# Will this change to a Trainium2 kernel pass its check?

The kernel runs 4 model parts in a row (lintf, samvit, mingru, tinystar) on the 8 cores of one Trainium2 chip. It is written with Tile and Bass and kept as a source tree under src/, which a build step joins into one file. The check builds it, runs it in the instruction-level simulator with the race detector on, and compares the outputs with a reference. The source before the change passes.

## The change

~~~diff
--- a/src/lintf/mlp.py
+++ b/src/lintf/mlp.py
@@ -48,10 +48,11 @@
     def gelu(self):
         for bank, tiles, m in self.ups:
             self.hid += gelu(self.p, self.p.t("l.rest"), self.p.bank[bank], tiles, self.p.t("l.cols"), C.BIAS_UP, m)
-    def down(self, half):
+    def down(self, quarter):
         p, part = self.p, self.p.bank[PARTS[1]]
-        steps = [(p.t("l.rest")[:, j, :], p.t("l.down")[:, j, :], self.hid[j], p.stream.mark(f"l.down{half}")) for j in range(4 * half, 4 * half + 4)]
-        return chain(p, part.ap, steps, None if half else part.free, part="next" if half else "first")
+        tiles = range(2 * quarter, 2 * quarter + 2)
+        steps = [(p.t("l.rest")[:, j, :], p.t("l.down")[:, j, :], self.hid[j], p.stream.mark(f"l.down{j // 4}")) for j in tiles]
+        return chain(p, part.ap, steps, None if quarter else part.free, part="next" if quarter else "first")
 def stage(p, x1, gap, behind):
     t, bank = p.t, p.bank[RESIDUAL]
     spin(p, 2, 2)
--- a/src/mingru/windows.py
+++ b/src/mingru/windows.py
@@ -13,16 +13,17 @@
     t, cols = p.t, p.t("m.cols")
     m = columns(p, cols[:, 0 : C.SHIFTED], [(t("m.tall"), [slice(0, 128)]), (t("m.wide"), FOUR)], 2, p.stream.mark("m.vec"), p.act)
     return p.pool.after(m).tensor_scalar(cols[:, C.SHIFTED : C.SHIFTED + 1], cols[:, C.BIAS_F : C.BIAS_F + 1], C.SHIFT, 0.5, ALU.add, ALU.mult)
-def stage(p, folds, ready, halves):
+def stage(p, folds, ready, halves, gap):
     t, bank = p.t, p.bank[0]
     out = view(bank, 4, C.ROWS)
     for k, s in enumerate(FOUR):
         lane = p.pe.after(folds, halves, bank.free)
         m = (lane if k == 3 else lane.quiet).matmul(out[:, k, :], t("s.halves0")[:, s], t("m.fold")[:, 0 : C.ROWS], start=True, stop=True)
+    gap()
     bank.free = x = p.dve.after(m).tensor_copy(t("m.xq"), out)
     sq = p.dve.after(x).tensor_tensor(t("m.sq"), t("m.xq"), t("m.xq"), ALU.mult)
     gain = t("m.cols")[:, C.GAIN_A : C.GAIN_A + 8 : 2]
-    return rms_norm(p, t("m.piece"), t("m.xq"), t("m.sq"), gain, (t("m.xg"), t("m.root")), C.EPS, p.bank[1], [sq, ready])
+    return rms_norm(p, t("m.piece"), t("m.xq"), t("m.sq"), gain, (t("m.xg"), t("m.root")), C.EPS, p.bank[2], [sq, ready])
 def rows(p, tails):
     t, fold, low, high = p.t, p.t("m.fold"), p.bank[2], p.bank[3]
     a = chain(p, low.ap[:N, :], [(fold, t("s.halves0"))], low.free)
--- a/src/schedule.py
+++ b/src/schedule.py
@@ -67,22 +67,23 @@
             halves, tails = s_mlp.stage(p, heads, rest)
             p.stream.through("m.wo", after=halves.here)
             ready = m_windows.ahead(p)
-            piece = m_windows.stage(p, folds, ready, halves.there)
+            piece = m_windows.stage(p, folds, ready, halves.there, lambda: rest.down(0))
+            rest.down(1)
             p.act.engine.preload_act_table(FN.Silu)
             pieces = exchange.gather(p, "pieces", t("m.pieces"), t("m.piece").rearrange("p k r -> p (k r)"), piece)
             p.stream.through("m.up", after=pieces.here)
             y1 = m_windows.rows(p, tails.there)
             t_query.ahead(p)
             p.dve.after(p.stream.mark("t.vec")).tensor_scalar(t("t.eighth"), t("t.rows")[0:2, :], 0.125, None, ALU.mult)
-            rest.down(0)
-            t_keys.turn(p, range(0, 5), (4, 5, 6, 7))
+            rest.down(2)
+            t_keys.turn(p, range(0, 4), (6, 7))
             g = m_scan.stage(p, pieces, ready)
             norm.roots(p)
             trail = exchange.scatter(p, "trail", t("m.gT"), t("m.g"), g)
             p.stream.through("m.down", after=trail.here)
             m_mlp.early(p, y1)
-            part = rest.down(1)
-            t_keys.turn(p, range(5, 12), (3, 4, 5, 6))
+            part = rest.down(3)
+            t_keys.turn(p, range(4, 12), (3, 4, 2))
             t_query.empty(p)
             y2, q1 = m_mlp.stage(p, trail, lambda: l_mlp.share(p, 1, side, part))
             norm.roots(p)
--- a/src/tinystar/attend.py
+++ b/src/tinystar/attend.py
@@ -57,18 +57,18 @@
 def stage(p, q, k, hT, gap):
     groups = range(C.GROUPS)
     raw = [scores(p, g, q, k) for g in groups]
-    v = new_rows(p, hT)
-    gap()
-    new = new_values(p, v)
     tops = [highest(p, g, raw[g]) for g in groups]
     marks = [raised(p, g, tops[g]) for g in groups]
-    kept = [keep_values(p, part) for part in new]
+    v = new_rows(p, hT)
     by_keys = [weights(p, 0, marks[0])]
     for g in groups:
         if g < 2:
             by_keys.append(weights(p, g + 1, marks[g + 1]))
         values(p, g, by_keys[g], None, range(5))
+        if g == 0:
+            kept = [keep_values(p, part) for part in new_values(p, v)]
     for g in groups:
         m = values(p, g, None, kept, (5,))
+    gap()
     return collected(p, m, p.dve.after(marks[-1]).reciprocal(p.t("t.inv"), p.t("t.tot")))
 
--- a/src/tinystar/keys.py
+++ b/src/tinystar/keys.py
@@ -1,16 +1,17 @@
 from src.common.turn import bf16
 def turn(p, seqs, banks):
-    t = p.t
-    ready = double(p, seqs)
-    for n, b in enumerate(seqs):
-        bank = p.bank[banks[n % len(banks)]]
-        dst = bf16(bank)[:, 0:384]
-        for i in range(3):
-            lane = p.pe.after(ready, p.stream.mark(f"t.kn{b // 4}"), bank.free)
-            src = t("t.kn")[:, b, 2 * i : 2 * i + 2, :].rearrange("p j e -> p (j e)")
-            m = (lane if i == 2 else lane.quiet).transpose(dst[:, i * 128 : i * 128 + 128], src, t("ident"))
-        out = t("t.kT")[:, b, :, :].rearrange("p i n -> p (i n)")
-        bank.free = p.dve.after(m).tensor_copy(out, dst) if n % 2 else p.act.after(m).copy(out, dst)
+    t, ready = p.t, double(p, seqs)
+    for n in range(0, len(seqs), 2):
+        pair = seqs[n : n + 2]
+        bank = p.bank[banks[n // 2 % len(banks)]]
+        dst = bf16(bank)[:, 0 : 384 * len(pair)]
+        for c, b in enumerate(pair):
+            for i in range(3):
+                lane = p.pe.after(ready, p.stream.mark(f"t.kn{b // 4}"), bank.free)
+                src, at = t("t.kn")[:, b, 2 * i : 2 * i + 2, :].rearrange("p j e -> p (j e)"), 384 * c + 128 * i
+                m = (lane if b == pair[-1] and i == 2 else lane.quiet).transpose(dst[:, at : at + 128], src, t("ident"))
+        out = t("t.kT")[:, pair[0] : pair[-1] + 1, :, :].rearrange("p b i n -> p (b i n)")
+        bank.free = p.dve.after(m).tensor_copy(out, dst) if n // 2 % 2 else p.act.after(m).copy(out, dst)
 def double(p, seqs):
     t, s = p.t, slice(seqs[0], seqs[-1] + 1)
     landed = p.stream.mark(*[f"t.kn{m}" for m in range(seqs[0] // 4, seqs[-1] // 4 + 1)])
~~~

## Review

The change moves matmul chains, bank choices and key transposes across engine order, so the schedule decides who precedes whom. The question is what src/schedule.py runs, in which order, and which stages lie between the moved calls.

~~~text
$ cat -n src/schedule.py | sed -n '1,80p'
1	from contextlib import ExitStack
2	from src.common import consts, exchange, norm, outputs, slots, warm
3	from src.common.isa import ALU, FN
4	from src.common.program import Program
5	from src.lintf import attend as l_attend
6	from src.lintf import loads as l_loads
7	from src.lintf import mix as l_mix
8	from src.lintf import mlp as l_mlp
9	from src.lintf import plan as l_plan
10	from src.mingru import config as m_config
11	from src.mingru import loads as m_loads
12	from src.mingru import mlp as m_mlp
13	from src.mingru import plan as m_plan
14	from src.mingru import scan as m_scan
15	from src.mingru import windows as m_windows
16	from src.samvit import attend as s_attend
17	from src.samvit import loads as s_loads
18	from src.samvit import mlp as s_mlp
19	from src.samvit import plan as s_plan
20	from src.samvit import scores as s_scores
21	from src.tinystar import attend as t_attend
22	from src.tinystar import keys as t_keys
23	from src.tinystar import loads as t_loads
24	from src.tinystar import mlp as t_mlp
25	from src.tinystar import plan as t_plan
26	from src.tinystar import query as t_query
27	from src.tinystar import total as t_total
28	PLAN = [*consts.PLAN, *slots.PLAN, *l_plan.PLAN, *s_plan.PLAN, *m_plan.PLAN, *t_plan.PLAN]
29	def fill(p, core):
30	    s_small, s_weights = s_loads.batches(p, core)
31	    m_small, gates, m_wo, m_mlp_weights = m_loads.batches(p)
32	    t_small, keys, values, t_first, t_late = t_loads.batches(p, core)
33	    for small in (s_small, m_small, t_small):
34	        p.stream.park(small)
35	    for batches in (s_weights, gates, keys, m_wo, m_mlp_weights, t_first, values, t_late):
36	        p.stream.add(batches)
37	def run(tc, ins, outs):
38	    with ExitStack() as stack, tc.manual_schedule():
39	        p = Program(tc, ins, outs, PLAN, stack)
40	        t, nc = p.t, p.nc
41	        p.stream.add(l_loads.batches(p))
42	        side = nc.vector.snap(nc.vector.partition_id() // 4)
43	        p.gathered = slots.gathered(p)
44	        with p.section("stack"):
45	            p.stream.through("l.rows2")
46	            core = nc.sync.partition_id()
47	            fill(p, core)
48	            norm.roots(p)
49	            consts.make(p)
50	            nc.gpsimd.remote_dma_hostgen_rebase()
51	            k, mine = l_attend.stage(p)
52	            states = exchange.gather(p, "states", t("l.states"), t("l.mine").rearrange("p j f -> p (j f)"), mine)
53	            s_attend.empty(p)
54	            p.stream.unpark("s.vec", "s.rows")
55	            p.stream.through("l.down1", after=states.here)
56	            part, rest = l_mlp.stage(p, l_mix.stage(p, k, states), lambda: s_attend.ahead(p), lambda: s_attend.prepare(p))
57	            norm.roots(p)
58	            send = l_mlp.share(p, 0, side, part)
59	            (rows,) = exchange.swap(p, send)
60	            p.stream.through("s.up2", after=rows.here)
61	            qk, v = s_attend.stage(p, l_mlp.output(p, 0, [rows.there, send[-1]]))
62	            folds = m_windows.prepare(p)
63	            mT = s_scores.stage(p, qk, v)
64	            (heads,) = exchange.swap(p, ("heads", t("s.other"), t("s.mT").rearrange("p j r -> p (j r)"), mT))
65	            p.stream.through("t.kn1", after=heads.here)
66	            s_mlp.early(p, mT)
67	            halves, tails = s_mlp.stage(p, heads, rest)
68	            p.stream.through("m.wo", after=halves.here)
69	            ready = m_windows.ahead(p)
70	            piece = m_windows.stage(p, folds, ready, halves.there)
71	            p.act.engine.preload_act_table(FN.Silu)
72	            pieces = exchange.gather(p, "pieces", t("m.pieces"), t("m.piece").rearrange("p k r -> p (k r)"), piece)
73	            p.stream.through("m.up", after=pieces.here)
74	            y1 = m_windows.rows(p, tails.there)
75	            t_query.ahead(p)
76	            p.dve.after(p.stream.mark("t.vec")).tensor_scalar(t("t.eighth"), t("t.rows")[0:2, :], 0.125, None, ALU.mult)
77	            rest.down(0)
78	            t_keys.turn(p, range(0, 5), (4, 5, 6, 7))
79	            g = m_scan.stage(p, pieces, ready)
80	            norm.roots(p)
~~~

src/schedule.py lines 66 to 79 show rest.down(0) after m_windows.rows and t_query.ahead, and t_keys.turn between it and m_scan.stage. Next: what calls follow line 80 and in what order?

~~~text
$ cat -n src/schedule.py | sed -n '80,125p'
80	            norm.roots(p)
81	            trail = exchange.scatter(p, "trail", t("m.gT"), t("m.g"), g)
82	            p.stream.through("m.down", after=trail.here)
83	            m_mlp.early(p, y1)
84	            part = rest.down(1)
85	            t_keys.turn(p, range(5, 12), (3, 4, 5, 6))
86	            t_query.empty(p)
87	            y2, q1 = m_mlp.stage(p, trail, lambda: l_mlp.share(p, 1, side, part))
88	            norm.roots(p)
89	            q, k, hT = t_query.stage(p, y2)
90	            outs = [(slots.by_fours(p.gathered[name]), lambda rank, name=name: t("m." + name)) for name in ("y1", "y2")]
91	            mT = t_attend.stage(p, q, k, hT, lambda: exchange.to_first(p, "y1y2", outs, [y1, m_mlp.output(p)]))
92	            h2 = t_mlp.project(p, mT)
93	            y0 = l_mlp.output(p, 1, q1)
94	            h2s = exchange.gather(p, "h2s", t("t.h2s"), t("t.h2T").rearrange("p k r -> p (k r)"), h2)
95	            own = lambda rank: t("l.y")[:, 1 - rank // 4, :]
96	            exchange.to_first(p, "y0", [(slots.by_rank(p.gathered["y0"]), own)], y0)
97	            for name in p.gathered:
98	                p.foreign.append((h2s.here.sem, h2s.here.count, p.gathered[name]))
99	            t_mlp.rows(p)
100	            warm.spin(p, 6, 2)
101	            part = t_mlp.stage(p, h2s)
102	            shares = exchange.scatter(p, "shares", t("t.shares"), t("t.part"), part, "R p (S c) -> S p R c")
103	            exchange.gather(p, "all", t("t.all"), t("t.y"), t_total.stage(p, shares))
104	        with tc.If(core == 0):
105	            outputs.copy(p, p.outs[1], p.gathered["y1"], 4)
106	            n = 8 * m_config.CRIT
107	            outputs.copy(p, p.outs[2][m_config.LENGTH - n :, :], p.gathered["y2"][:n, :], 3)
108	            outputs.copy(p, p.outs[2][: m_config.LENGTH - n, :], p.gathered["y2"][n:, :], 7)
109	            outputs.copy(p, p.outs[0], p.gathered["y0"], 8)
110	        nc.scalar.dma_start(out=p.outs[3], in_=t("t.all").rearrange("p s c -> p (s c)"))
~~~

The order up to m_scan.stage is known from src/schedule.py lines 38 to 79. The question is how src/lintf/mlp.py sets PARTS, the hid list and the part bank, and who frees that bank.

~~~text
$ cat -n src/lintf/mlp.py | sed -n '1,80p'
1	from concourse import bass
2	from src.common import exchange
3	from src.common.gelu import gelu, up, up_gelu
4	from src.common.isa import ALU, FN
5	from src.common.mm import bias_row, chain
6	from src.common.norm import centred, statistics
7	from src.common.turn import bf16, scaled, turn
8	from src.common.vectors import FOUR, hidden
9	from src.common.warm import pace, spin
10	from src.lintf import config as C
11	from src.lintf.mix import ALL, RESIDUAL
12	PARTS = (4, 1)
13	def norm(p, x1, gap):
14	    t, cols, bank = p.t, p.t("l.cols"), p.bank[RESIDUAL]
15	    root = statistics(p, bank.ap, [ALL], t("stat"), t("mean"), t("root")[:, 0:1], C.EPS, x1)
16	    p.act.engine.preload_act_table(FN.Gelu_apprx_tanh)
17	    gap()
18	    spin(p, 2, 2, after=p.steps[0])
19	    spin(p, 2, 2, after=p.steps[1])
20	    xn = centred(p, t("l.xn"), bank.ap, t("mean"), t("root")[:, 0:1], root)
21	    bank.free = xn
22	    low, high = turn(p, t("l.xn"), (4, 5), (FOUR[0:2], FOUR[2:4]), xn)
23	    marks = []
24	    for lane, b, turned, first in ((p.dve, 4, low, 0), (p.act, 5, high, 2)):
25	        for n in range(2):
26	            k = first + n
27	            m = scaled(p, lane, t("l.h2T")[:, k, :], bf16(p.bank[b])[:, n * 128 : n * 128 + 128],
28	                       C.column(cols, C.NORM_M, k, C.GAIN), C.column(cols, C.NORM_M, k, C.BIAS), turned)
29	        p.bank[b].free = m
30	        marks.append(m)
31	    return marks
32	def rows_of(p, slot):
33	    return p.t("l.h2s")[:, slot, :].rearrange("p (k r) -> p k r", k=4)
34	def product(p, there):
35	    t, part = p.t, p.bank[PARTS[0]]
36	    landed = [p.stream.mark("l.up")] * 2
37	    hid = up_gelu(p, t("l.hid"), rows_of(p, 0), t("l.up"), t("l.cols"), C.BIAS_UP, (0, 1), there, landed, units=hidden(8))
38	    steps = [(t("l.hid")[:, j, :], t("l.down")[:, j, :], hid[j], p.stream.mark(f"l.down{j // 4}")) for j in range(8)]
39	    return chain(p, part.ap, steps, part.free)
40	class Rest:
41	    def __init__(self, p, there):
42	        self.p, self.there, self.ups, self.hid = p, there, [], []
43	    def up(self, half, bank):
44	        p = self.p
45	        tiles = range(4 * half, 4 * half + 4)
46	        m = up(p, p.bank[bank], tiles, 128, rows_of(p, 1), p.t("l.up"), hidden(8), [self.there, p.stream.mark("l.up")])
47	        self.ups.append((bank, tiles, m))
48	    def gelu(self):
49	        for bank, tiles, m in self.ups:
50	            self.hid += gelu(self.p, self.p.t("l.rest"), self.p.bank[bank], tiles, self.p.t("l.cols"), C.BIAS_UP, m)
51	    def down(self, half):
52	        p, part = self.p, self.p.bank[PARTS[1]]
53	        steps = [(p.t("l.rest")[:, j, :], p.t("l.down")[:, j, :], self.hid[j], p.stream.mark(f"l.down{half}")) for j in range(4 * half, 4 * half + 4)]
54	        return chain(p, part.ap, steps, None if half else part.free, part="next" if half else "first")
55	def stage(p, x1, gap, behind):
56	    t, bank = p.t, p.bank[RESIDUAL]
57	    spin(p, 2, 2)
58	    h2 = norm(p, x1, gap)
59	    there, here = exchange.share(p, "h2", [t("l.h2s")[:, k, :] for k in range(2)], t("l.h2T").rearrange("p k r -> p (k r)"), h2)
60	    p.stream.through("s.wk", after=here)
61	    m = chain(p, bank.ap, [bias_row(p, t("l.rows"), C.ROW_DOWN, ALL, 128)], bank.free, part="next")
62	    bank.free = p.residual = p.act.after(m).copy(t("l.x1z")[:, 0, :], bank.ap)
63	    behind()
64	    spin(p, 2, 2)
65	    pace(p, 2, 3, t("l.xn"), h2)
66	    return product(p, there[0]), Rest(p, there[1])
67	def share(p, slot, side, part):
68	    t, bank = p.t, p.bank[PARTS[slot]]
69	    own = 1 - side if slot == 0 else side
70	    residual = t("l.x1z")[:, bass.ds(own, 1), :].rearrange("p a n -> p (a n)")
71	    bank.free = p.dve.after(part, p.residual, p.empty).tensor_tensor(t("l.q")[:, slot, :], bank.ap, residual, ALU.add)
72	    return f"q{slot}", t("l.qfar")[:, slot, :], t("l.q")[:, slot, :], bank.free
73	def output(p, slot, ready):
74	    t, s = p.t, slice(slot, slot + 1)
75	    return p.dve.after(ready).tensor_tensor(t("l.y")[:, s, :], t("l.q")[:, s, :], t("l.qfar")[:, s, :], ALU.add)
~~~

src/schedule.py lines 83 to 103 give the late order, and src/lintf/mlp.py lines 12 and 51 to 54 put the rest chain in bank 1 until share reads it at line 71. Candidate hazards: bank 1 open longer, bank 2 and bank 7 reuse, waits on kT banks, engine order. Bank 1 must stay untouched from the first quarter to share. src/schedule.py line 70 calls m_windows.stage, whose norm bank moves from 1 to 2. The question is which lines of src/mingru/windows.py touch banks 0 to 3 and what they wait on.

~~~text
$ cat -n src/mingru/windows.py | sed -n '1,60p'
1	from src.common.isa import ALU
2	from src.common.mm import chain
3	from src.common.thin import rms_norm, view
4	from src.common.vectors import FOUR, columns
5	from src.mingru import config as C
6	N = C.OWN
7	def prepare(p):
8	    t, ident = p.t, p.t("ident")
9	    p.pool.after(p.empty).tensor_tensor(t("m.fold"), ident[:, 0:64], ident[:, 64:128], ALU.add)
10	    p.pool.tensor_copy(t("m.order")[:, 0 : C.CRIT], ident[:N, C.REST : C.ROWS])
11	    return p.pool.tensor_copy(t("m.order")[:, C.CRIT : C.ROWS], ident[:N, 0 : C.REST])
12	def ahead(p):
13	    t, cols = p.t, p.t("m.cols")
14	    m = columns(p, cols[:, 0 : C.SHIFTED], [(t("m.tall"), [slice(0, 128)]), (t("m.wide"), FOUR)], 2, p.stream.mark("m.vec"), p.act)
15	    return p.pool.after(m).tensor_scalar(cols[:, C.SHIFTED : C.SHIFTED + 1], cols[:, C.BIAS_F : C.BIAS_F + 1], C.SHIFT, 0.5, ALU.add, ALU.mult)
16	def stage(p, folds, ready, halves):
17	    t, bank = p.t, p.bank[0]
18	    out = view(bank, 4, C.ROWS)
19	    for k, s in enumerate(FOUR):
20	        lane = p.pe.after(folds, halves, bank.free)
21	        m = (lane if k == 3 else lane.quiet).matmul(out[:, k, :], t("s.halves0")[:, s], t("m.fold")[:, 0 : C.ROWS], start=True, stop=True)
22	    bank.free = x = p.dve.after(m).tensor_copy(t("m.xq"), out)
23	    sq = p.dve.after(x).tensor_tensor(t("m.sq"), t("m.xq"), t("m.xq"), ALU.mult)
24	    gain = t("m.cols")[:, C.GAIN_A : C.GAIN_A + 8 : 2]
25	    return rms_norm(p, t("m.piece"), t("m.xq"), t("m.sq"), gain, (t("m.xg"), t("m.root")), C.EPS, p.bank[1], [sq, ready])
26	def rows(p, tails):
27	    t, fold, low, high = p.t, p.t("m.fold"), p.bank[2], p.bank[3]
28	    a = chain(p, low.ap[:N, :], [(fold, t("s.halves0"))], low.free)
29	    b = chain(p, high.ap[:N, 0:256], [(fold, t("s.halves1"))], [tails, high.free])
30	    low.free = p.dve.after(a).tensor_copy(t("m.y1")[:, 0:512], low.ap[:N, :])
31	    high.free = p.act.after(b).copy(t("m.y1")[:, 512:768], high.ap[:N, 0:256])
32	    return [low.free, high.free]
~~~

src/schedule.py line 91 calls t_attend.stage with a gap that moves to its end. The question is which banks and tiles src/tinystar/attend.py uses in scores, weights and values.

~~~text
$ cat -n src/tinystar/attend.py | sed -n '1,80p'
1	from src.common.isa import ALU, FN, XY
2	from src.common.turn import bf16
3	from src.tinystar import config as C
4	from src.tinystar.query import keep_values, new_rows, new_values
5	ODD = 321
6	MIX = 3
7	def scores(p, g, q, k):
8	    t, pair = p.t, p.pairs[1 + g]
9	    for s in range(C.PER_GROUP):
10	        b, out = C.PER_GROUP * g + s, slice(C.PAD * s, C.PAD * s + C.PAD)
11	        for half in range(2):
12	            lo = 64 * half
13	            lane = p.pe.after(q, k, p.bank[2 + 2 * g].free, p.bank[3 + 2 * g].free)
14	            lane.quiet.matmul(pair[out, half, 0:384], t("t.qq")[lo : lo + 64, b, :], t("t.kT")[lo : lo + 64, b, :, :].rearrange("p i n -> p (i n)"), start=True, stop=True)
15	    ones = t("ident")[0:1, 0:1].to_broadcast([1, 128])
16	    return p.pe.after(p.voids).matmul(pair[:, 1, ODD:384], ones, t("t.void"), start=False, stop=True, skip_group_check=True)
17	def highest(p, g, m):
18	    return p.dve.after(m).tensor_reduce(p.t("t.top")[:, g : g + 1], p.pairs[1 + g][:, :, 0:384], XY, ALU.max, negate=True)
19	def raised(p, g, top):
20	    t, pair = p.t, p.pairs[1 + g]
21	    m = p.act.after(top).activation(t("t.pr")[:, g, :, :], pair[:, :, 0:384], FN.Exp, bias=t("t.top")[:, g : g + 1], accum_out=t("t.tot")[:, g : g + 1])
22	    p.bank[2 + 2 * g].free = p.bank[3 + 2 * g].free = m
23	    return m
24	def weights(p, g, m):
25	    t, bank = p.t, p.bank[2 + 2 * g]
26	    dst = bf16(bank)[:, 0:768].rearrange("p (j r) -> p j r", j=6)
27	    for j in range(6):
28	        lane = p.pe.after(m, bank.free)
29	        a = (j // 2) * 128
30	        k = (lane if j == 5 else lane.quiet).transpose(dst[:, j, :], t("t.pr")[:, g, j % 2, a : a + 128], t("ident"))
31	    bank.free = p.dve.after(k).tensor_copy(t("t.prT")[:, g, :, :], dst)
32	    return bank.free
33	def values(p, g, m, v, blocks):
34	    t, out = p.t, p.bank[MIX].ap[:, 64 * g : 64 * g + 64]
35	    for j in blocks:
36	        n = 128 if j < 5 else 65
37	        for s in range(C.PER_GROUP):
38	            b, rows = C.PER_GROUP * g + s, slice(C.PAD * s, C.PAD * s + C.PAD)
39	            lane = p.pe.after(m, p.stream.mark("t.vn0", "t.vn1", "t.vn2"), v if j == 5 else None, p.bank[MIX].free)
40	            last = j == 5 and s == 3 and g == C.GROUPS - 1
41	            r = (lane if last else lane.quiet).matmul(out[rows, :], t("t.prT")[:n, g, j, rows], t("t.vn")[:n, b, j, :], start=g == 0 and j == 0, stop=j == 5, skip_group_check=True)
42	    return r
43	def collected(p, m, inv):
44	    t, bank = p.t, p.bank[6]
45	    src = p.bank[MIX].ap[:, 0:192].rearrange("p (g e) -> p g e", g=3)
46	    d = p.dve.after(m, inv).tensor_tensor(t("t.mix"), src, t("t.inv").rearrange("p (g a) -> p g a", a=1).to_broadcast([128, 3, 64]), ALU.mult)
47	    p.bank[MIX].free = d
48	    dst = bf16(bank)[0:64, 0:384]
49	    for g in range(C.GROUPS):
50	        lane = p.pe.after(d, bank.free)
51	        k = (lane if g == 2 else lane.quiet).transpose(dst[:, 128 * g : 128 * g + 128], t("t.mix")[:, g, :], t("ident"))
52	    by_seq = dst.rearrange("p (b r) -> p b r", r=C.PAD)
53	    for par in range(2):
54	        d = p.dve.after(k).tensor_copy(t("t.mT")[64 * par : 64 * par + 64, :, :], by_seq[:, :, 6 * par : 6 * par + 6].rearrange("p b j -> p j b"))
55	    bank.free = d
56	    return d
57	def stage(p, q, k, hT, gap):
58	    groups = range(C.GROUPS)
59	    raw = [scores(p, g, q, k) for g in groups]
60	    v = new_rows(p, hT)
61	    gap()
62	    new = new_values(p, v)
63	    tops = [highest(p, g, raw[g]) for g in groups]
64	    marks = [raised(p, g, tops[g]) for g in groups]
65	    kept = [keep_values(p, part) for part in new]
66	    by_keys = [weights(p, 0, marks[0])]
67	    for g in groups:
68	        if g < 2:
69	            by_keys.append(weights(p, g + 1, marks[g + 1]))
70	        values(p, g, by_keys[g], None, range(5))
71	    for g in groups:
72	        m = values(p, g, None, kept, (5,))
73	    return collected(p, m, p.dve.after(marks[-1]).reciprocal(p.t("t.inv"), p.t("t.tot")))
~~~

src/tinystar/attend.py puts pair g in banks 2+2g and 3+2g, mixes values in bank 3 (line 6), and the values chain sets start in the matmuls of group 0, block 0 (line 41). The question is which banks and tiles new_rows, new_values and keep_values use in src/tinystar/query.py.

~~~text
$ cat -n src/tinystar/query.py | sed -n '1,75p'
1	from src.common.isa import ALU
2	from src.common.mm import bias_col, bias_row, chain, cols_by, rows_by
3	from src.common.thin import layer_norm, over_rows, tile, view
4	from src.common.vectors import columns
5	from src.tinystar import config as C
6	from src.tinystar.residual import early
7	B = C.SEQS
8	def ahead(p):
9	    t, pool = p.t, p.pool
10	    m = columns(p, t("t.cols"), [(t("t.tall"), [tile(0)])], 3, p.stream.mark("t.vec"), p.act)
11	    bias = t("t.cols")[:, C.BIAS_Q : C.BIAS_Q + 6]
12	    p.bias_q = pool.after(m).tensor_scalar(bias, bias, C.SCALE, None, ALU.mult)
13	    pool.tensor_copy(t("t.swap")[:, 0:64], t("ident")[:, 64:128])
14	    pool.tensor_copy(t("t.swap")[:, 64:128], t("ident")[:, 0:64])
15	    p.voids = pool.memset(t("t.void"), C.VOID)
16	    p.prepared = pool.after(p.stream.mark("t.pick")).tensor_copy(t("t.sel"), t("t.pick"))
17	def empty(p):
18	    p.zeros = p.pool.memset(p.t("t.qq"), 0.0)
19	def norm(p, out, x, xb, order, gain, bias, ready, x_ready=None):
20	    t, cols = p.t, p.t("t.cols")
21	    room = [t("t.c")[:, 0 : x.shape[1], :], t("t.sq")[:, 0 : x.shape[1], :], t("t.cg"), t("t.root")]
22	    return layer_norm(p, out, x, xb, order, cols[:, gain : gain + 6], cols[:, bias : bias + 6], room, C.EPS, p.bank[0], ready, x_ready)
23	def stage(p, y2):
24	    t, cols = p.t, p.t("t.cols")
25	    x = t("m.yT")[:, :, 0:B]
26	    hT = norm(p, t("t.hT"), x, x, C.ORDER, C.GAIN_A, C.BIAS_A, y2)
27	    p.res = early(p, y2)
28	    p.doubled = p.dve.after(p.stream.mark("t.wk")).tensor_copy(t("t.wk")[:, :, 1, :], t("t.wk")[:, :, 0, :])
29	    q, qb = None, p.bank[1]
30	    for j in range(6):
31	        q = chain(p, qb.ap[:, j * B : j * B + B], cols_by(t("t.hT"), t("t.wq"), tile(j)), [hT, p.stream.mark("t.wq0", "t.wq1"), qb.free])
32	    q = p.dve.after(q, p.bias_q).scalar_tensor_tensor(t("t.qT"), view(qb, 6, B), C.SCALE, over_rows(cols[:, C.BIAS_Q : C.BIAS_Q + 6], B), ALU.mult, ALU.add)
33	    qb.free = q
34	    s = chain(p, p.bank[0].ap[:, 0 : 6 * B], [(t("t.swap"), t("t.qT").rearrange("p k r -> p (k r)"))], [q, p.prepared, p.bank[0].free])
35	    swapped = view(p.bank[0], 6, B)
36	    marks = []
37	    for lo, even, odd in ((0, t("t.qT"), swapped), (64, swapped, t("t.qT"))):
38	        for first, src in ((0, even), (6, odd)):
39	            dst, part = t("t.qq")[lo : lo + 64, :, first : first + 6], src[lo : lo + 64, :, :].rearrange("p k r -> p r k")
40	            marks.append(p.act.after(s, p.zeros).copy(dst, part) if src is swapped else p.dve.after(s, p.zeros).tensor_copy(dst, part))
41	    p.bank[0].free = marks
42	    return marks, new_key(p, hT), hT
43	def new_key(p, hT):
44	    t, kb = p.t, p.bank[2]
45	    wk = t("t.wk").rearrange("p k a e -> p k (a e)")
46	    k = chain(p, kb.ap[:, 0:B], cols_by(t("t.hT"), wk, tile(0)) + [bias_col(p, t("t.rows"), C.ROW_K, tile(0), B)], [hT, p.doubled, kb.free])
47	    kb.free = p.act.after(k).copy(t("t.kT")[64:128, :, 2, 64], kb.ap[64:128, 0:B])
48	    return kb.free
49	def new_rows(p, hT):
50	    t, vb = p.t, p.bank[0]
51	    steps = rows_by(t("t.hT"), t("t.wv"), slice(0, 64)) + [bias_row(p, t("t.rows"), C.ROW_V, slice(0, 64), B)]
52	    v = chain(p, vb.ap[:B, 0:64], steps, [hT, vb.free, p.stream.mark("t.wv")])
53	    vb.free = p.act.after(v).copy(t("t.vnew"), vb.ap[:B, 0:64])
54	    return vb.free
55	def new_values(p, v):
56	    t, marks = p.t, []
57	    for bank, seqs in ((0, range(0, 8)), (1, range(8, B))):
58	        for b in seqs:
59	            lane = p.pe.after(v, p.bank[bank].free)
60	            out = p.bank[bank].ap[64:65, (b % 8) * 64 : (b % 8) * 64 + 64]
61	            m = (lane if b == seqs[-1] else lane.quiet).matmul(out, t("ident")[:B, b : b + 1], t("t.vnew"), start=True, stop=True)
62	        marks.append((bank, seqs, m))
63	    return marks
64	def keep_values(p, part):
65	    bank, seqs, m = part
66	    src = p.bank[bank].ap[64:65, 0 : 64 * len(seqs)].rearrange("p (b e) -> p b e", e=64)
67	    dst = p.t("t.vn")[64:65, seqs[0] : seqs[-1] + 1, 5, :]
68	    p.bank[bank].free = p.act.after(m, p.stream.mark("t.vn0", "t.vn1", "t.vn2")).copy(dst, src)
69	    return p.bank[bank].free
~~~

query.py line 31 uses bank 1 and new_values uses banks 0 and 1, and the moved gap calls m_mlp.output (src/schedule.py line 91). The question is which banks output and the gate and up chains of src/mingru/mlp.py use and wait on.

~~~text
$ cat -n src/mingru/mlp.py | sed -n '1,60p'
1	from src.common import exchange
2	from src.common.isa import ALU, FN
3	from src.common.mm import bias_col, chain
4	from src.common.thin import onto_tiles, rms_norm, rows_again, tile, turned_product, view
5	from src.common.turn import bf16
6	from src.common.warm import spin
7	from src.mingru import config as C
8	RESIDUAL = 7
9	RING = ((1, 2), (3, 4))
10	HALF = 3
11	def rows_of(p, who):
12	    return view(p.bank[RESIDUAL], 4, C.BOTH)[:, :, who * C.ROWS : (who + 1) * C.ROWS]
13	def early(p, y1):
14	    t, bank = p.t, p.bank[RESIDUAL]
15	    steps = [(k, *step) for k in range(4) for step in ((t("m.y1")[:, tile(k)], t("m.order")), bias_col(p, t("m.rows"), 0, tile(k), C.ROWS))]
16	    return onto_tiles(p, rows_of(p, 0), steps, [y1, bank.free])
17	def stage(p, trail, other):
18	    t, rows, bank = p.t, C.ROWS, p.bank[RESIDUAL]
19	    x1, h2T = rows_of(p, 0), t("m.h2")[:, 0, :]
20	    steps = [(r, t("m.gT")[:, r, :]) for r in range(8)]
21	    m = turned_product(p, bank, t("m.wo"), steps, rows, 4, [trail.there, p.stream.mark("m.wo")], onto=True, pitch=C.BOTH)
22	    sq = p.act.after(m).activation(t("m.sq"), x1, FN.Square)
23	    spin(p, 5, 2)
24	    gain = t("m.cols")[:, C.GAIN_M : C.GAIN_M + 4]
25	    h2 = rms_norm(p, h2T.rearrange("p (k r) -> p k r", k=4), x1, t("m.sq"), gain, (t("m.xg"), t("m.root")), C.EPS, p.bank[0], sq)
26	    p.act.engine.preload_act_table(FN.Silu)
27	    (far,) = exchange.swap(p, ("m_h2", t("m.h2")[:, 1, :], h2T, h2))
28	    p.stream.through("t.wq1", after=far.here)
29	    send = other()
30	    spin(p, 5, 3)
31	    hid, both = [], t("m.h2").rearrange("p s (k r) -> p s k r", k=4)
32	    for c, (gb, ub) in enumerate(RING):
33	        for b, w in ((gb, t("m.gate")), (ub, t("m.up"))):
34	            for n in range(HALF):
35	                cols = slice(n * C.BOTH, (n + 1) * C.BOTH)
36	                m = chain(p, p.bank[b].ap[:, cols], [(w[:, k, tile(HALF * c + n)], both[:, :, k, :]) for k in range(4)], [h2, far.there, p.stream.mark("m.gate", "m.up"), p.bank[b].free])
37	            if b == gb:
38	                g = p.act.after(m).activation(t("m.sg")[:, HALF * c : HALF * c + HALF, :], view(p.bank[gb], HALF, C.BOTH), FN.Silu)
39	        hid.append(p.dve.after(m, g).tensor_tensor(t("m.hid")[:, HALF * c : HALF * c + HALF, :], view(p.bank[ub], HALF, C.BOTH), t("m.sg")[:, HALF * c : HALF * c + HALF, :], ALU.mult))
40	        p.bank[gb].free, p.bank[ub].free = g, hid[-1]
41	    steps = [(j, t("m.hid")[:, j, :], hid[j // HALF], p.stream.mark("m.down")) for j in range(2 * HALF)]
42	    m = turned_product(p, bank, t("m.down"), steps, C.BOTH, 4, onto=True)
43	    share = p.dve.after(m).tensor_copy(t("m.pT"), rows_of(p, 1))
44	    swapped, later = exchange.swap(p, ("m_p", t("m.far"), t("m.pT").rearrange("p k r -> p (k r)"), share), send)
45	    p.stream.through("t.down", after=swapped.here)
46	    other = t("m.far").rearrange("p (k r) -> p k r", k=4)
47	    parts = [p.dve.after(swapped.there, share).tensor_tensor(t("m.yT")[:, :, s], x1[:, :, s], other[:, :, s], ALU.add) for s in (slice(0, C.CRIT), slice(C.CRIT, rows))]
48	    bank.free = parts[1]
49	    return parts[0], [later.there, send[-1]]
50	def output(p):
51	    t, bank = p.t, p.bank[1]
52	    m = rows_again(p, bank, t("m.yT"), p.bank[RESIDUAL].free)
53	    bank.free = p.act.after(m).copy(t("m.y2"), bf16(bank, C.ROWS)[:, 0:512])
54	    return bank.free
~~~

Moved accesses touch m.yT, m.y2, l.rest, l.down, t.kT and t.vn; their placement is unseen. The question is which plan lines give regions and offsets to tiles in src/mingru/plan.py.

~~~text
$ grep -rnE . src/mingru/plan.py
1:from src.common.arena import pack
2:from src.common.isa import BF16, F32
3:FIRST, A, G, M, T = "l_attend", "m_scan", "m_gates", "m_mlp", "t_attend"
4:PLAN = [
5:    *pack("const", 1024, ("s_attend", M), [
6:        ("m.tall", (6, 128), BF16),
7:        ("m.wide", (1, 512), BF16),
8:        ("m.rows", (1, 512), BF16),
9:        ("m.cols", (128, 15), F32),
10:        ("m.fold", (128, 64), BF16),
11:        ("m.order", (64, 40), BF16),
12:    ]),
13:    *pack("w3", 0, (FIRST, M), [
14:        ("m.wy", (128, 4, 128), BF16),
15:        ("m.wu", (128, 4, 128), BF16),
16:        ("m.wf", (128, 4, 128), BF16),
17:        ("m.wo", (128, 8, 512), BF16),
18:    ]),
19:    *pack("w1", 0, ("m_scan", M), [
20:        ("m.gate", (128, 4, 768), BF16),
21:        ("m.up", (128, 4, 768), BF16),
22:    ]),
23:    *pack("w2", 14336, ("m_scan", M), [("m.down", (128, 6, 512), BF16)]),
24:    *pack("act", 0, (A, T), [("m.y1", (64, 768), BF16)]),
25:    *pack("act", 2048, (A, M), [
26:        ("m.xq", (128, 4, 40), BF16),
27:        ("m.sq", (128, 4, 40), BF16),
28:        ("m.xg", (128, 4, 40), F32),
29:        ("m.root", (128, 40), F32),
30:        ("m.piece", (128, 4, 40), BF16),
31:    ]),
32:    *pack("act", 5120, (A, M), [
33:        ("m.th", (128, 320), F32),
34:        ("m.keep", (128, 320), F32),
35:        ("m.feed", (128, 320), F32),
36:        ("m.trail", (128, 320), F32),
37:        ("m.side", (128, 320), F32),
38:        ("m.g", (128, 8, 40), BF16),
39:    ]),
40:    *pack("act", 12288, (A, T), [
(47 lines in all)
~~~

The tinystar tiles may lie over m or l tiles. The question is which regions and offsets src/tinystar/plan.py gives.

~~~text
$ grep -rnE . src/tinystar/plan.py
1:from src.common.arena import pack
2:from src.common.isa import BF16, F32
3:FIRST, A, M, S = "l_attend", "t_attend", "t_mlp", "t_sum"
4:PLAN = [
5:    *pack("const", 4608, ("s_attend", S), [
6:        ("t.cols", (128, 40), F32),
7:        ("t.tall", (39, 128), BF16),
8:        ("t.sel", (12, 96), BF16),
9:        ("t.swap", (128, 128), BF16),
10:    ]),
11:    *pack("const", 15616, (FIRST, S), [
12:        ("t.rows", (4, 768), BF16),
13:        ("t.eighth", (2, 768), BF16),
14:        ("t.pick", (12, 96), F32),
15:        ("t.void", (1, 63), BF16),
16:    ]),
17:    *pack("w4", 0, (FIRST, A), [("t.kn", (128, 12, 6, 64), BF16)]),
18:    *pack("w4", 9216, ("m_mlp", A), [("t.vn", (128, 12, 6, 64), BF16)]),
19:    *pack("w4", 18432, ("s_mlp", A), [("t.kT", (128, 12, 3, 128), BF16)]),
20:    *pack("w1", 36864, ("m_scan", A), [
21:        ("t.wq", (128, 6, 768), BF16),
22:        ("t.wk", (128, 6, 2, 64), BF16),
23:        ("t.wv", (128, 6, 64), BF16),
24:    ]),
25:    *pack("w2", 20480, ("m_scan", S), [
26:        ("t.wo", (128, 6, 768), BF16),
27:        ("t.up", (128, 6, 384), BF16),
28:        ("t.down", (128, 3, 768), BF16),
29:    ]),
30:    *pack("act", 2048, (A, S), [
31:        ("t.c", (128, 6, 12), F32),
32:        ("t.sq", (128, 6, 12), BF16),
33:        ("t.cg", (128, 6, 12), F32),
34:        ("t.root", (128, 12), F32),
35:        ("t.hT", (128, 6, 12), BF16),
36:        ("t.xb", (128, 6, 12), BF16),
37:        ("t.qT", (128, 6, 12), BF16),
38:        ("t.vnew", (12, 64), BF16),
39:        ("t.top", (128, 3), F32),
40:        ("t.tot", (128, 3), F32),
(60 lines in all)
~~~

The list of src/mingru/plan.py stopped at line 40. The question is where m.yT and m.y2 lie.

~~~text
$ cat -n src/mingru/plan.py | sed -n '40,60p'
40	    *pack("act", 12288, (A, T), [
41	        ("m.sg", (128, 6, 80), F32),
42	        ("m.hid", (128, 6, 80), BF16),
43	        ("m.pT", (128, 4, 40), BF16),
44	        ("m.yT", (128, 4, 40), BF16),
45	        ("m.y2", (40, 512), BF16),
46	    ]),
47	]
~~~

The delayed y1y2 send reads m.y1 and m.y2, which src/mingru/plan.py keeps only through t_attend. The list of src/tinystar/plan.py stopped at line 40. The question is which t tiles share bytes of act with m.y1, m.yT or m.y2, and from which stage.

~~~text
$ cat -n src/tinystar/plan.py | sed -n '40,75p'
40	        ("t.tot", (128, 3), F32),
41	        ("t.inv", (128, 3), F32),
42	        ("t.mT", (128, 6, 12), BF16),
43	        ("t.h2T", (128, 6, 12), BF16),
44	    ]),
45	    *pack("act", 4096, (A, S), [
46	        ("t.qq", (128, 12, 32), BF16),
47	        ("t.mix", (128, 3, 64), BF16),
48	        ("t.x1", (12, 768), BF16),
49	        ("t.hid", (128, 3, 96), BF16),
50	        ("t.res", (128, 6, 12), F32),
51	    ]),
52	    *pack("w2", 0, (A, S), [
53	        ("t.pr", (128, 3, 2, 384), BF16),
54	        ("t.prT", (128, 3, 6, 128), BF16),
55	    ]),
56	    *pack("w2", 9216, (M, S), [
57	        ("t.part", (96, 768), BF16),
58	        ("t.y", (96, 96), BF16),
59	    ]),
60	]
~~~

src/mingru/windows.py line 25 passes bank 1 to rms_norm, bank 2 after the change, and src/mingru/mlp.py uses turned_product and rows_again. The question is which reads of a bank in src/common/thin.py come after the free mark.

~~~text
$ cat -n src/common/thin.py | sed -n '1,75p'
1	from src.common.isa import ALU
2	from src.common.mm import chain
3	from src.common.norm import root_of
4	from src.common.turn import bf16
5	def tile(k):
6	    return slice(128 * k, 128 * k + 128)
7	def view(bank, tiles, rows):
8	    return bank.ap[:, 0 : tiles * rows].rearrange("p (k r) -> p k r", k=tiles)
9	def turned_product(p, bank, w, steps, rows, tiles, ready=None, onto=False, pitch=None):
10	    pitch = pitch or rows
11	    for i, (k, x, *marks) in enumerate(steps):
12	        for j in range(tiles):
13	            last = i == len(steps) - 1 and j == tiles - 1
14	            lane = p.pe.after(ready, marks, None if onto else bank.free)
15	            m = (lane if last else lane.quiet).matmul(
16	                bank.ap[:, j * pitch : j * pitch + rows], w[:, k, tile(j)], x,
17	                start=i == 0 and j == 0 and not onto, stop=last, skip_group_check=True)
18	    return m
19	def onto_tiles(p, out, steps, ready):
20	    for i, (k, a, b) in enumerate(steps):
21	        lane = p.pe.after(ready)
22	        m = (lane if i == len(steps) - 1 else lane.quiet).matmul(out[:, k, :], a, b, start=i == 0, stop=True, skip_group_check=True)
23	    return m
24	def sums(p, bank, parts, ready):
25	    ones = p.t("ones").to_broadcast([128, 128])
26	    return chain(p, bank.ap[:, 0 : parts[0].shape[-1]], [(ones, x) for x in parts], [ready, bank.free])
27	def over_tiles(x, tiles):
28	    rows = x.shape[-1]
29	    return x.rearrange("p (a r) -> p a r", a=1).to_broadcast([128, tiles, rows])
30	def over_rows(columns, rows):
31	    tiles = columns.shape[-1]
32	    return columns.rearrange("p (k a) -> p k a", a=1).to_broadcast([128, tiles, rows])
33	def rms_norm(p, out, x, sq, gain, room, eps, bank, ready):
34	    scaled, root = room
35	    tiles, rows = x.shape[1], x.shape[2]
36	    m = sums(p, bank, [sq[:, k, :] for k in range(tiles)], ready)
37	    g = p.dve.after(ready).tensor_tensor(scaled, x, over_rows(gain, rows), ALU.mult)
38	    m = bank.free = root_of(p, root, bank.ap[:, 0:rows], 1.0 / (128 * tiles), eps, m)
39	    return p.dve.after(g, m).tensor_tensor(out, scaled, over_tiles(root, tiles), ALU.mult)
40	def layer_norm(p, out, x, xb, order, gain, bias, room, eps, bank, ready, x_ready=None):
41	    centred, sq, scaled, root = room
42	    tiles, rows, n = x.shape[1], x.shape[2], 128 * len(order)
43	    m = sums(p, bank, [xb[:, k, :] for k in order], ready)
44	    mean = over_tiles(bank.ap[:, 0:rows], tiles)
45	    c = p.dve.after(m, ready, x_ready).scalar_tensor_tensor(centred, mean, -1.0 / n, x, ALU.mult, ALU.add)
46	    bank.free = c
47	    m = p.dve.after(c).tensor_tensor(sq, centred, centred, ALU.mult)
48	    m = sums(p, bank, [sq[:, k, :] for k in order], m)
49	    parts = [(0, tiles)] + ([(tiles, len(order))] if len(order) > tiles else [])
50	    for a, b in parts:
51	        g = p.dve.after(c).tensor_tensor(scaled[:, a:b, :], centred[:, 0 : b - a, :], over_rows(gain[:, a:b], rows), ALU.mult)
52	    m = bank.free = root_of(p, root, bank.ap[:, 0:rows], 1.0 / n, eps, m)
53	    m = p.dve.after(g, m).tensor_tensor(scaled, scaled, over_tiles(root, len(order)), ALU.mult)
54	    return p.dve.after(m).tensor_tensor(out, scaled, over_rows(bias, rows), ALU.add)
55	def rows_again(p, bank, src, ready):
56	    dst, tiles = bf16(bank, src.shape[-1]), src.shape[1]
57	    for k in range(tiles):
58	        lane = p.pe.after(ready, bank.free)
59	        m = (lane if k == tiles - 1 else lane.quiet).transpose(dst[:, tile(k)], src[:, k, :], p.t("ident"))
60	    return m
~~~

thin.py line 38 frees the norm bank at root_of; act bytes of m.yT and m.y2 (from 12288) carry no t tile in the plan lines read.

## Verdict

1. The change splits the rest chain into quarters, pairs key transposes, and moves new_values and the y1y2 send inside attention.
2. Bank 1 stays open longer: rms_norm moves to bank 2, columns uses 2 and 3 (mingru/windows.py 14, query.py 10), turn uses 6, 7, then 3, 4, 2; share precedes RING (mingru/mlp.py 29 to 36).
3. Bank 2: sums wait bank.free (thin.py 26) and rows waits root_of's mark (thin.py 38, windows.py 28).
4. kT: new_key writes column 64 after hT, whose last DVE mark follows turn's DVE copies and, through the wait on root_of's ACT mark (thin.py 52 to 53), turn's ACT copies.
5. output in bank 1 waits bank.free (thin.py 58), left by keep_values. Bank 7's free is now raised's mark, but scores already waited parts[1] through bank 7 (attend.py 13).
6. Attention order: new_values waits on new_rows' ACT copy and the free marks of banks 0 and 1 (query.py 59); that copy now follows the raised instructions on ACT, which wait on highest, which waits on scores; no cycle.
7. The risk that weighs most is the later gap, where output reads m.yT and the send reads m.y1 and m.y2: they lie at act 0 and from 12288, while t tiles lie at 2048 and 4096 (plan files), below 12288.
8. Key marks: double waits t.kn0, then t.kn1 and t.kn2 (keys.py, in the diff).

Forecast: passes.

## The check

~~~text
tile_stack_lintf_samvit_mingru_tinystar.py: 46 modules, 1739 lines
Relative error of output 0 in the simulator: 3.418e-03
Relative error of output 1 in the simulator: 4.462e-03
Relative error of output 2 in the simulator: 5.450e-03
Relative error of output 3 in the simulator: 6.437e-03
1 passed
~~~

## What the pass rests on

The verdict was right: the check passed, with relative errors from 3.418e-03 to 6.437e-03. The question is whether the choice of bank 2 for the norm sums in src/mingru/windows.py is what keeps bank 1 safe while the rest chain is open.

The choice of bank 2 for rms_norm in src/mingru/windows.py likely guards the open rest chain in bank 1. With bank 1, the sums chain starts anew over columns that rest.down(0) has just filled, and root_of lets ACT read those columns. rest.down(1) then follows on PE with ready None and waits for hid and l.down marks, none of which names the ACT read. Its matmuls write the whole bank, so the ACT Ln read and the PE write lack an order and the race detector should stop the run.

~~~diff
--- a/src/mingru/windows.py
+++ b/src/mingru/windows.py
@@ -23,7 +23,7 @@
     bank.free = x = p.dve.after(m).tensor_copy(t("m.xq"), out)
     sq = p.dve.after(x).tensor_tensor(t("m.sq"), t("m.xq"), t("m.xq"), ALU.mult)
     gain = t("m.cols")[:, C.GAIN_A : C.GAIN_A + 8 : 2]
-    return rms_norm(p, t("m.piece"), t("m.xq"), t("m.sq"), gain, (t("m.xg"), t("m.root")), C.EPS, p.bank[2], [sq, ready])
+    return rms_norm(p, t("m.piece"), t("m.xq"), t("m.sq"), gain, (t("m.xg"), t("m.root")), C.EPS, p.bank[1], [sq, ready])
 def rows(p, tails):
     t, fold, low, high = p.t, p.t("m.fold"), p.bank[2], p.bank[3]
     a = chain(p, low.ap[:N, :], [(fold, t("s.halves0"))], low.free)
~~~

The report should be a PsumBankConflict in PSUM pair0 between the ACT Ln read of bank 1 in root_of and the PE matmuls of rest.down(1). Without that report, output 0 would likely have wrong values.

~~~text
tile_stack_lintf_samvit_mingru_tinystar.py: 46 modules, 1739 lines
E   concourse.bass_interp.WorkerRaceCondition: Worker process crashed during simulation: 1 (exit code 1), 2 (exit code 1), 4 (exit code 1), 5 (exit code 1), 6 (exit code 1)
E   Worker 1 raised bass_rust.PsumBankConflict: PSUM bank conflict (core 0): PE WRITE(pair0) and the earlier Activation READ(pair0) both use PSUM bank 1, partitions 0-31, and nothing orders them: the earlier instruction is Activation instruction #94 and engine PE is only synchronized with Activation instructions through #93. Two engines may not access one 2048-byte PSUM bank within the same 32-partition quadrant at the same time, reads included and whether or not their bytes overlap (here partitions 0-127 on Activation and 0-127 on PE): the bank is one single-ported RAM per partition and the hardware does not arbitrate. On trn2 the NEFF runs to completion and NRT reports TRAINIUM_NC_ERROR_TYPE_PSUM_COLLISION (NRT_EXEC_COMPLETED_WITH_ERR, code 1004), a colliding read can return corrupted data and a colliding Activation or DVE write is mostly dropped; measured for every pairing of a PE write, an Activation read or write and a DVE read or write in one block, clean across quadrants and across banks. Order the two with a semaphore wait, or put them on different banks. (neuron-cc's schedul
E   Prior Instruction I-2524 : ACT Activation wait:S[lane_pe]>=78 out=[dt.float32@timed_kernel/m.root_2513_set:[[40, 128], [1, 40]]] in=[dt.float32@pair0_set+512:[[1024, 128], [1, 40]], dt.float32@timed_kernel/eps_169_set+1:[[3, 128], [1, 1]], 0.001953125, 0] func=ActivationFunctionType.Ln  update:S[lane_act]++1 layer=timed_kernel
E   Current Instruction I-2530 :  PE Matmult out=[dt.float32@pair0_set+512:[[1024, 128], [1, 512]]] in=[dt.bfloat16@timed_kernel/l.down_106_set+1024:[[4096, 128], [1, 512]], dt.bfloat16@timed_kernel/l.rest_2413_set+256:[[1024, 128], [1, 128]]] start_tensor_calc=False stop_tensor_calc=False tile_size=(128, 128) tile_position=(0, 0)  layer=timed_kernel
E   Prior READ AP: PhysicalAccessPattern(ap=[[1024, 128], [1, 40]], offset=512, dtype=dt.float32, dynamic_ap_info=None, memref='pair0', memsetref='pair0_set', shape_register=None, bass_ap=None)
E   Current WRITE AP: PhysicalAccessPattern(ap=[[1024, 128], [1, 512]], offset=512, dtype=dt.float32, dynamic_ap_info=None, memref='pair0', memsetref='pair0_set', shape_register=None, bass_ap=None)
E   Prior Instruction Traceback:
E     File "test_sim_stack_lintf_samvit_mingru_tinystar.py", line 1161, in test_tile_stack_lintf_samvit_mingru_tinystar
E       _rtest()
E     File "test_sim_stack_lintf_samvit_mingru_tinystar.py", line 867, in test_tile_stack_lintf_samvit_mingru_tinystar
E       _ret = tile_stack_lintf_samvit_mingru_tinystar_kernel(tc, ins, outs)
E     File "src/main.py:18, in tile_stack_lintf_samvit_mingru_tinystar_kernel
E       schedule__run(tc, ins, outs)
E     File "src/schedule.py:70, in schedule__run
E       piece = mingru_windows__stage(p, folds, ready, halves.there, lambda: rest.down(0))
E     File "src/mingru/windows.py:26, in mingru_windows__stage
E       return common_thin__rms_norm(p, t("m.piece"), t("m.xq"), t("m.sq"), gain, (t("m.xg"), t("m.root")), mingru_config__EPS, p.bank[1], [sq, ready])
E     File "src/common/thin.py:38, in common_thin__rms_norm
E       m = bank.free = common_norm__root_of(p, root, bank.ap[:, 0:rows], 1.0 / (128 * tiles), eps, m)
E     File "src/common/norm.py:7, in common_norm__root_of
E       m = p.act.after(ready, p.eps_ready).activation(root, total, common_isa__FN.Ln, bias=p.t("eps")[: root.shape[0], column : column + 1], scale=scale)
E     File "src/common/lanes.py:38, in <lambda>
E       return lambda *args, **how: self.issue(op, True, args, how)
E     File "src/common/lanes.py:30, in issue
E       inst = getattr(self.engine, op)(*args, **how)
E   Current Instruction Traceback:
E     File "test_sim_stack_lintf_samvit_mingru_tinystar.py", line 1161, in test_tile_stack_lintf_samvit_mingru_tinystar
E       _rtest()
E     File "test_sim_stack_lintf_samvit_mingru_tinystar.py", line 867, in test_tile_stack_lintf_samvit_mingru_tinystar
E       _ret = tile_stack_lintf_samvit_mingru_tinystar_kernel(tc, ins, outs)
E     File "src/main.py:18, in tile_stack_lintf_samvit_mingru_tinystar_kernel
E       schedule__run(tc, ins, outs)
E     File "src/schedule.py:71, in schedule__run
E       rest.down(1)
E     File "src/lintf/mlp.py:55, in down
E       return common_mm__chain(p, part.ap, steps, None if quarter else part.free, part="next" if quarter else "first")
E     File "src/common/mm.py:5, in common_mm__chain
E       m = (lane if last else lane.quiet).matmul(out, a, b, start=part != "next" and i == 0, stop=last, skip_group_check=part is not None)
E     File "src/common/lanes.py:9, in <lambda>
E       return lambda *args, **how: self.lane.issue(op, False, args, how)
E     File "src/common/lanes.py:30, in issue
E       inst = getattr(self.engine, op)(*args, **how)
E   (The other workers' errors are in this exception's `raised`, and on stderr.)
1 failed
~~~

## Why

The change opens the rest chain in bank 1 earlier: src/schedule.py has rest.down(0) run inside m_windows.stage and rest.down(1) right after it. Only quarter 0 waits on part.free; later quarters pass None to chain. src/mingru/windows.py moves its rms_norm sums to bank 2, and that version passed. With only bank 1 put back, worker 1 raised PsumBankConflict, reported under WorkerRaceCondition: nothing ordered the Matmult of rest.down(1) after root_of's ACT Ln read. The runs isolate this bank choice, not the paired key transposes or the reordered attention.

In these runs, norm sums in bank 1 between the first two parts of the chain in that bank failed, while sums in bank 1 before a first part that waits on part.free, or in bank 2 between the parts, passed.

Read before the verdict: src/schedule.py:1-80, src/schedule.py:80-125, src/lintf/mlp.py:1-80, src/mingru/windows.py:1-60, src/tinystar/attend.py:1-80, src/tinystar/query.py:1-75, src/mingru/mlp.py:1-60, src/mingru/plan.py:40-60, src/tinystar/plan.py:40-75, src/common/thin.py:1-75.
